# Will this change to a Trainium2 kernel pass its check?

The kernel runs 3 model parts in a row (qwen306, citri, f5) on the 8 cores of one Trainium2 chip. It is written with Tile and Bass and kept as a source tree under src/, which a build step joins into one file. The check builds it, runs it in the instruction-level simulator with the race detector on, and compares the outputs with a reference. The source before the change passes.

## The change

~~~diff
--- a/src/qwen306/attention.py
+++ b/src/qwen306/attention.py
@@ -4,7 +4,7 @@
 from src.qwen306.qkv import STEPS, Qkv
 ORDER = (0, 1, 2, 3, 4, 5, 7, 6)
 EARLY = 4
-BESIDE = {8: 2, 9: 3, 10: 3}
+BESIDE = {9: 2, 10: 3, 11: 3}
 def place_of(q, i):
     if i in A_TILES:
         j = 2 * (i - 3)
@@ -29,7 +29,7 @@
             keys = x.ev_r[ORDER[u // 2]]
             if u < 2 * EARLY:
                 return ar.bank(7 * (u % 2)), (keys, a.exp.get(u - 2), x.ev_t[7])
-            return ar.psum[u % 2], (keys, a.exp.get(u - 2), a.exp.get(u - 3), x.ev_r[7], x.ev_q[7])
+            return ar.psum[u % 2], (keys, a.exp.get(u - 2), a.exp.get(u - 3), x.ev_r[7], x.ev_q[7], x.ev_q[6])
         a = Attention(k, s, [i + 1 for i in ORDER], q, 64, scores, collect, room, lambda u: u < 2 * EARLY or 7 in x.ev_r)
         units = a.run()
         for t in range(STEPS):
--- a/src/qwen306/plan.py
+++ b/src/qwen306/plan.py
@@ -15,7 +15,8 @@
     "t1": (38400, [P, 2, 384], BF16),
     "t2": (39936, [P, 2, 384], BF16),
     "rop": (41472, [P, 2, 384], BF16),
-    "junkx": (43008, [P, 1024], BF16),
+    "junkx0": (43008, [P, 1024], BF16),
+    "junkx1": (16384, [P, 1024], BF16),
     "junk": (28672, [P, 2, 384], BF16),
     "stat": (45056, [P, 128], F32),
     "qkT": (45568, [P, 3, 1024], BF16),
--- a/src/qwen306/qkv.py
+++ b/src/qwen306/qkv.py
@@ -2,15 +2,15 @@
 from src.qwen306.config import D, EPS, HEAD, KT, SCALE, TILES
 from src.qwen306.plan import QKV
 ALU, ACT = mybir.AluOpType, mybir.ActivationFunctionType
-STEPS = TILES + 3
-TURN_X, TURN_HEADS, PROJECT = (0, 7), 1, (2, 3)
+STEPS = TILES + 4
+TURN_X, TURN_HEADS, PROJECT = (0, 7), 1, (2, 3, 4)
 class Qkv:
     def __init__(self, k, s):
         self.k, self.s, st = k, s, k.q["stat"]
         self.ssx, self.ex, self.rx, self.eex = (st[:, 8 * i : 8 * i + 8] for i in range(4))
         self.ssh = st[:, 32:56].rearrange("p (i h) -> p i h", h=3)
         self.w, self.scaled = {n: k.stream.use(s, f"w{n}")[0].t for n, _, _ in QKV}, {}
-        self.pe_t, self.ev_t, self.pe_q, self.ev_q, self.roped, self.pe_r, self.ev_r, self.rstd, self.qk, self.ee = ({} for _ in range(10))
+        self.pe_t, self.ev_t, self.pe_q, self.ev_q, self.roped, self.pe_r, self.ev_r, self.rstd, self.qk, self.ee, self.sums, self.head_r = ({} for _ in range(12))
     def step(self, t):
         if t < TILES:
             self.turn_x(t)
@@ -20,14 +20,14 @@
             self.project(t - 1)
         if t < TILES:
             self.row_stats(t)
-        if 1 <= t <= TILES:
-            self.normed(t - 1)
+        if 2 <= t < TILES + 2:
+            self.normed(t - 2)
         if t == 2:
             self.rope_tables()
-        if 2 <= t < TILES + 2:
-            self.rotate(t - 2)
-        if t >= 3:
-            self.turn_heads(t - 3)
+        if 3 <= t < TILES + 3:
+            self.rotate(t - 3)
+        if t >= 4:
+            self.turn_heads(t - 4)
     def turn_x(self, i):
         nc, q, s = self.k.nc, self.k.q, self.s
         bank = self.k.arena.bank16(TURN_X[i % 2])
@@ -39,9 +39,13 @@
         self.ev_t[i] = s.dve(nc.vector.tensor_copy(q["xT"][:, i % 4].rearrange("p k n -> p (k n)"), bank))
     def row_stats(self, i):
         nc, q, s = self.k.nc, self.k.q, self.s
-        s.act.need(self.rstd.get(i - 1))
-        a = s.act(nc.scalar.activation(q["junkx"][:], q[f"xin{i}"][:], ACT.Square, accum_out=self.ssx[:, i : i + 1]))
         col = lambda ap: ap[:, i : i + 1]
+        x, junk, who = q[f"xin{i}"][:], q[f"junkx{i % 2}"][:], (s.act, s.dve)[i % 2]
+        who.need(self.rstd.get(i - 2))
+        if i % 2:
+            a = s.dve(nc.vector.scalar_tensor_tensor(out=junk, in0=x, scalar=1.0, in1=x, op0=ALU.mult, op1=ALU.mult, accum_out=col(self.ssx)))
+        else:
+            a = s.act(nc.scalar.activation(junk, x, ACT.Square, accum_out=col(self.ssx)))
         s.pool.need(a)
         a = s.pool(nc.gpsimd.tensor_scalar(out=col(self.ex), in0=col(self.ssx), scalar1=1.0 / D, scalar2=EPS, op0=ALU.mult, op1=ALU.add))
         s.pool.need(a)
@@ -69,25 +73,26 @@
         s.ends_at(self.tables, q["gain"], q["cos"], q["sin"])
     def project(self, i):
         nc, q, s = self.k.nc, self.k.q, self.s
-        acc, r = self.k.arena.bank(PROJECT[i % 2]), self.ssh[:, i, :]
-        s.pe.need(self.ev_t[i], self.ev_q.get(i - 2))
+        acc, r = self.k.arena.bank(PROJECT[i % 3]), self.ssh[:, i, :]
+        s.pe.need(self.ev_t[i], self.ev_q.get(i - 3))
         for name, at, n in QKV:
             s.pe.need(self.scaled[name])
             for kk in range(KT):
                 m = nc.tensor.matmul(acc[:, at : at + n], q["xT"][:, i % 4, kk, :], self.w[name][:, n * kk : n * kk + n], start=kk == 0, stop=kk == KT - 1)
         self.pe_q[i] = s.pe(m)
-        s.act.need(self.pe_q[i], self.ev_q.get(i - 2))
+        s.act.need(self.pe_q[i], self.sums.get(i - 2))
         for h in range(3):
             sums = s.act(nc.scalar.activation(q["junk"][:, i % 2, 128 * h : 128 * h + 128], acc[:, 128 * h : 128 * h + 128], ACT.Square, accum_out=r[:, h : h + 1]))
+        self.sums[i] = sums
         s.pool.need(sums, self.ee.get(i))
         m = s.pool(nc.gpsimd.tensor_scalar(out=r, in0=r, scalar1=1.0 / HEAD, scalar2=self.eex[:, i : i + 1], op0=ALU.mult, op1=ALU.add))
         s.pool.need(m)
         s.pool.need(s.pool(nc.gpsimd.tensor_tensor(out=r, in0=r, in1=self.k.consts.minus_half[:].to_broadcast([128, 3]), op=ALU.pow)))
-        self.head_r = s.pool(nc.gpsimd.tensor_scalar(out=r[:, 2:3], in0=r[:, 2:3], scalar1=SCALE, scalar2=None, op0=ALU.mult))
+        self.head_r[i] = s.pool(nc.gpsimd.tensor_scalar(out=r[:, 2:3], in0=r[:, 2:3], scalar1=SCALE, scalar2=None, op0=ALU.mult))
     def normed(self, i):
         nc, q, s = self.k.nc, self.k.q, self.s
-        acc = self.k.arena.bank(PROJECT[i % 2])
-        s.act.need(self.head_r, self.roped.get(i - 2))
+        acc = self.k.arena.bank(PROJECT[i % 3])
+        s.act.need(self.head_r[i], self.roped.get(i - 2))
         for h in range(3):
             cut = slice(128 * h, 128 * h + 128)
             self.qk[i] = s.act(nc.scalar.activation(q["qk"][:, i % 2, cut], acc[:, cut], ACT.Identity, scale=self.ssh[:, i, h : h + 1]))
@@ -123,6 +128,6 @@
         for i in range(TILES):
             s.ends_at(self.roped[i], q[f"xin{i}"])
         s.ends_at(self.pe_q[7], q["xT"])
-        s.ends_at(self.roped[7], *(q[n] for n in ("qk", "ropeA", "ropeB", "t1", "t2", "junk", "junkx")), self.k.consts.minus_half)
+        s.ends_at(self.roped[7], *(q[n] for n in ("qk", "ropeA", "ropeB", "t1", "t2", "junk", "junkx0", "junkx1")), self.k.consts.minus_half)
         s.ends_at(self.pe_r[7], q["rop"])
 
~~~

## Review

The diff moves normed, rotate and turn_heads one step later, gives PROJECT three banks, and splits junkx into two tiles, junkx1 at offset 16384. This look opens lines 1-80 of src/qwen306/qkv.py, the file with most hunks: which waits guard each tile and bank there before the change?

~~~text
$ cat -n src/qwen306/qkv.py | sed -n '1,80p'
1	from concourse import mybir
2	from src.qwen306.config import D, EPS, HEAD, KT, SCALE, TILES
3	from src.qwen306.plan import QKV
4	ALU, ACT = mybir.AluOpType, mybir.ActivationFunctionType
5	STEPS = TILES + 3
6	TURN_X, TURN_HEADS, PROJECT = (0, 7), 1, (2, 3)
7	class Qkv:
8	    def __init__(self, k, s):
9	        self.k, self.s, st = k, s, k.q["stat"]
10	        self.ssx, self.ex, self.rx, self.eex = (st[:, 8 * i : 8 * i + 8] for i in range(4))
11	        self.ssh = st[:, 32:56].rearrange("p (i h) -> p i h", h=3)
12	        self.w, self.scaled = {n: k.stream.use(s, f"w{n}")[0].t for n, _, _ in QKV}, {}
13	        self.pe_t, self.ev_t, self.pe_q, self.ev_q, self.roped, self.pe_r, self.ev_r, self.rstd, self.qk, self.ee = ({} for _ in range(10))
14	    def step(self, t):
15	        if t < TILES:
16	            self.turn_x(t)
17	        if t == 0:
18	            self.scale_weights()
19	        if 1 <= t <= TILES:
20	            self.project(t - 1)
21	        if t < TILES:
22	            self.row_stats(t)
23	        if 1 <= t <= TILES:
24	            self.normed(t - 1)
25	        if t == 2:
26	            self.rope_tables()
27	        if 2 <= t < TILES + 2:
28	            self.rotate(t - 2)
29	        if t >= 3:
30	            self.turn_heads(t - 3)
31	    def turn_x(self, i):
32	        nc, q, s = self.k.nc, self.k.q, self.s
33	        bank = self.k.arena.bank16(TURN_X[i % 2])
34	        s.pe.need(self.ev_t.get(i - 2))
35	        for kk in range(KT):
36	            m = nc.tensor.transpose(bank[:, 128 * kk : 128 * kk + 128], q[f"xin{i}"][:, kk::8], self.k.consts.ident[:])
37	        self.pe_t[i] = s.pe(m)
38	        s.dve.need(self.pe_t[i], self.pe_q.get(i - 4))
39	        self.ev_t[i] = s.dve(nc.vector.tensor_copy(q["xT"][:, i % 4].rearrange("p k n -> p (k n)"), bank))
40	    def row_stats(self, i):
41	        nc, q, s = self.k.nc, self.k.q, self.s
42	        s.act.need(self.rstd.get(i - 1))
43	        a = s.act(nc.scalar.activation(q["junkx"][:], q[f"xin{i}"][:], ACT.Square, accum_out=self.ssx[:, i : i + 1]))
44	        col = lambda ap: ap[:, i : i + 1]
45	        s.pool.need(a)
46	        a = s.pool(nc.gpsimd.tensor_scalar(out=col(self.ex), in0=col(self.ssx), scalar1=1.0 / D, scalar2=EPS, op0=ALU.mult, op1=ALU.add))
47	        s.pool.need(a)
48	        self.ee[i] = s.pool(nc.gpsimd.tensor_scalar(out=col(self.eex), in0=col(self.ex), scalar1=EPS, scalar2=None, op0=ALU.mult))
49	        self.rstd[i] = s.pool(nc.gpsimd.tensor_tensor(out=col(self.rx), in0=col(self.ex), in1=self.k.consts.minus_half[:], op=ALU.pow))
50	    def scale_weights(self):
51	        nc, q, s = self.k.nc, self.k.q, self.s
52	        for name, _, n in QKV:
53	            for kk in range(KT):
54	                w, g = self.w[name][:, n * kk : n * kk + n], q["ga"][:, kk : kk + 1]
55	                if name == "v":
56	                    m = s.act(nc.scalar.activation(w, w, ACT.Copy, scale=g))
57	                else:
58	                    m = s.dve(nc.vector.tensor_scalar(out=w, in0=w, scalar1=g, scalar2=None, op0=ALU.mult))
59	            self.scaled[name] = m
60	        s.ends_at(self.scaled["k"], q["ga"])
61	    def rope_tables(self):
62	        nc, q, s = self.k.nc, self.k.q, self.s
63	        for kind in range(2):
64	            wide = lambda e: q["gain"][:, 128 * kind + e : 128 * kind + e + 64].unsqueeze(1).to_broadcast([128, 8, 64])
65	            for e in (0, 64):
66	                nc.vector.tensor_tensor(out=q["ropeA"][:, :, kind, e : e + 64], in0=q["cos"][:], in1=wide(e), op=ALU.mult)
67	            nc.vector.scalar_tensor_tensor(out=q["ropeB"][:, :, kind, 0:64], in0=q["sin"][:], scalar=-1.0, in1=wide(64), op0=ALU.mult, op1=ALU.mult)
68	            self.tables = s.dve(nc.vector.tensor_tensor(out=q["ropeB"][:, :, kind, 64:128], in0=q["sin"][:], in1=wide(0), op=ALU.mult))
69	        s.ends_at(self.tables, q["gain"], q["cos"], q["sin"])
70	    def project(self, i):
71	        nc, q, s = self.k.nc, self.k.q, self.s
72	        acc, r = self.k.arena.bank(PROJECT[i % 2]), self.ssh[:, i, :]
73	        s.pe.need(self.ev_t[i], self.ev_q.get(i - 2))
74	        for name, at, n in QKV:
75	            s.pe.need(self.scaled[name])
76	            for kk in range(KT):
77	                m = nc.tensor.matmul(acc[:, at : at + n], q["xT"][:, i % 4, kk, :], self.w[name][:, n * kk : n * kk + n], start=kk == 0, stop=kk == KT - 1)
78	        self.pe_q[i] = s.pe(m)
79	        s.act.need(self.pe_q[i], self.ev_q.get(i - 2))
80	        for h in range(3):
~~~

Lines 14-49 show the step order and row_stats serialised by rstd[i-1] on one junkx; they did not show releases or the later stages. This look reads the rest of src/qwen306/qkv.py: what do normed, rotate and turn_heads wait for, which banks do they use, and where is each tile ended?

~~~text
$ cat -n src/qwen306/qkv.py | sed -n '80,130p'
80	        for h in range(3):
81	            sums = s.act(nc.scalar.activation(q["junk"][:, i % 2, 128 * h : 128 * h + 128], acc[:, 128 * h : 128 * h + 128], ACT.Square, accum_out=r[:, h : h + 1]))
82	        s.pool.need(sums, self.ee.get(i))
83	        m = s.pool(nc.gpsimd.tensor_scalar(out=r, in0=r, scalar1=1.0 / HEAD, scalar2=self.eex[:, i : i + 1], op0=ALU.mult, op1=ALU.add))
84	        s.pool.need(m)
85	        s.pool.need(s.pool(nc.gpsimd.tensor_tensor(out=r, in0=r, in1=self.k.consts.minus_half[:].to_broadcast([128, 3]), op=ALU.pow)))
86	        self.head_r = s.pool(nc.gpsimd.tensor_scalar(out=r[:, 2:3], in0=r[:, 2:3], scalar1=SCALE, scalar2=None, op0=ALU.mult))
87	    def normed(self, i):
88	        nc, q, s = self.k.nc, self.k.q, self.s
89	        acc = self.k.arena.bank(PROJECT[i % 2])
90	        s.act.need(self.head_r, self.roped.get(i - 2))
91	        for h in range(3):
92	            cut = slice(128 * h, 128 * h + 128)
93	            self.qk[i] = s.act(nc.scalar.activation(q["qk"][:, i % 2, cut], acc[:, cut], ACT.Identity, scale=self.ssh[:, i, h : h + 1]))
94	        s.act.need(self.rstd[i])
95	        self.ev_q[i] = s.act(nc.scalar.activation(q["V"][:, i, :], acc[:, 384:512], ACT.Identity, scale=self.rx[:, i : i + 1]))
96	    def rotate(self, i):
97	        nc, q, s = self.k.nc, self.k.q, self.s
98	        s.dve.need(self.tables, self.qk[i])
99	        qk, t1, t2, rop = (q[n][:, i % 2, :] for n in ("qk", "t1", "t2", "rop"))
100	        a, b = q["ropeA"][:, i], q["ropeB"][:, i]
101	        for h0, h1, kind in ((0, 2, 0), (2, 3, 1)):
102	            cut = lambda ap, c0, c1: ap.rearrange("p (h e) -> p h e", e=128)[:, h0:h1, c0:c1]
103	            wide = lambda ap, c0, c1: ap[:, kind : kind + 1, c0:c1].to_broadcast([128, h1 - h0, c1 - c0])
104	            nc.vector.tensor_tensor(out=cut(t1, 0, 128), in0=cut(qk, 0, 128), in1=wide(a, 0, 128), op=ALU.mult)
105	            nc.vector.tensor_tensor(out=cut(t2, 0, 64), in0=cut(qk, 64, 128), in1=wide(b, 0, 64), op=ALU.mult)
106	            m = s.dve(nc.vector.tensor_tensor(out=cut(t2, 64, 128), in0=cut(qk, 0, 64), in1=wide(b, 64, 128), op=ALU.mult))
107	        s.dve.need(m, self.pe_r.get(i - 2))
108	        self.roped[i] = s.dve(nc.vector.tensor_tensor(out=rop, in0=t1, in1=t2, op=ALU.add))
109	    def turn_heads(self, i):
110	        nc, q, s = self.k.nc, self.k.q, self.s
111	        bank = self.k.arena.bank16(TURN_HEADS)[:, 0:384]
112	        s.pe.need(self.roped[i], self.ev_r.get(i - 1))
113	        for h in range(3):
114	            m = nc.tensor.transpose(bank[:, 128 * h : 128 * h + 128], q["rop"][:, i % 2, 128 * h : 128 * h + 128], self.k.consts.ident[:])
115	        self.pe_r[i] = s.pe(m)
116	        mover, dst, src = s.act if i > 5 else s.dve, q["qkT"][:, :, 128 * i : 128 * i + 128], bank.rearrange("p (h n) -> p h n", h=3)
117	        mover.need(self.pe_r[i])
118	        self.ev_r[i] = mover(nc.scalar.copy(dst, src) if i > 5 else nc.vector.tensor_copy(dst, src))
119	    def close(self):
120	        q, s = self.k.q, self.s
121	        for name, _, _ in QKV:
122	            self.k.stream.free(s, f"w{name}", self.pe_q[7])
123	        for i in range(TILES):
124	            s.ends_at(self.roped[i], q[f"xin{i}"])
125	        s.ends_at(self.pe_q[7], q["xT"])
126	        s.ends_at(self.roped[7], *(q[n] for n in ("qk", "ropeA", "ropeB", "t1", "t2", "junk", "junkx")), self.k.consts.minus_half)
127	        s.ends_at(self.pe_r[7], q["rop"])
~~~

Lines 87-118 show normed reading the PROJECT bank as its last user through ev_q, and line 126 ending junkx at roped[7] only. The diff also edits BESIDE and the waits of the score units after the early ones in src/qwen306/attention.py. This look asks: which banks do the early units and psum slots take, and at which step do they start?

~~~text
$ cat -n src/qwen306/attention.py | sed -n '1,75p'
1	from src.common.attend import Attention
2	from src.common.order import Section
3	from src.qwen306.config import A_TILES, B_TILES
4	from src.qwen306.qkv import STEPS, Qkv
5	ORDER = (0, 1, 2, 3, 4, 5, 7, 6)
6	EARLY = 4
7	BESIDE = {8: 2, 9: 3, 10: 3}
8	def place_of(q, i):
9	    if i in A_TILES:
10	        j = 2 * (i - 3)
11	        return q["mixS"][:, 0, j : j + 2, :, :], 2
12	    j = 16 * B_TILES.index(i)
13	    return q["mixS"][:, 1, :, :, j : j + 16], 8
14	def attention(k):
15	    nc, q, c, ar = k.nc, k.q, k.consts, k.arena
16	    with Section(k, "qwen_attention") as s:
17	        x = Qkv(k, s)
18	        def scores(u, acc):
19	            i, h = ORDER[u // 2], u % 2
20	            n = 128 * (i + 1)
21	            for c0 in range(0, n, 512):
22	                c1 = min(c0 + 512, n)
23	                nc.tensor.matmul(acc[:, c0:c1], q["qkT"][:, h, 128 * i : 128 * i + 128], q["qkT"][:, 2, c0:c1], start=True, stop=c1 < n)
24	            return nc.tensor.matmul(acc[:, n - 128 : n], c.ident[:], c.mask[:], start=False, stop=True)
25	        def collect(t, acc):
26	            dst, ns = place_of(q, ORDER[t])
27	            return s.act(nc.scalar.copy(dst, acc.rearrange("p (h s t) -> p s h t", h=2, s=ns)))
28	        def room(u):
29	            keys = x.ev_r[ORDER[u // 2]]
30	            if u < 2 * EARLY:
31	                return ar.bank(7 * (u % 2)), (keys, a.exp.get(u - 2), x.ev_t[7])
32	            return ar.psum[u % 2], (keys, a.exp.get(u - 2), a.exp.get(u - 3), x.ev_r[7], x.ev_q[7])
33	        a = Attention(k, s, [i + 1 for i in ORDER], q, 64, scores, collect, room, lambda u: u < 2 * EARLY or 7 in x.ev_r)
34	        units = a.run()
35	        for t in range(STEPS):
36	            for _ in range(BESIDE.get(t, 0)):
37	                next(units)
38	            x.step(t)
39	        for _ in units:
40	            pass
41	        x.close()
42	        s.ends_at(a.score[15], q["qkT"], c.mask)
43	        s.ends_at(a.out[7], q["mixS"])
~~~

The diff puts junkx1 at offset 16384 in src/qwen306/plan.py. This look asks: which other tiles lie within bytes 16384 to 18432 there, and how are the offsets of live tiles placed against them?

~~~text
$ cat -n src/qwen306/plan.py | sed -n '1,70p'
1	from src.common.arena import BF16, F32, P
2	from src.qwen306.config import GROUPS
3	QKV = (("q", 0, 256), ("k", 256, 128), ("v", 384, 128))
4	TABLE = {
5	    **{f"xin{i}": (2048 * i, [P, 1024], BF16) for i in range(8)},
6	    "xT": (66048, [P, 4, 8, 128], BF16),
7	    "ropeA": (20480, [P, 8, 2, 128], BF16),
8	    "ropeB": (24576, [P, 8, 2, 128], BF16),
9	    "cos": (32768, [P, 8, 64], BF16),
10	    "sin": (33792, [P, 8, 64], BF16),
11	    "gain": (35840, [P, 256], BF16),
12	    "ga16": (36352, [P, 8], BF16),
13	    "ga": (36384, [P, 8], F32),
14	    "qk": (36864, [P, 2, 384], BF16),
15	    "t1": (38400, [P, 2, 384], BF16),
16	    "t2": (39936, [P, 2, 384], BF16),
17	    "rop": (41472, [P, 2, 384], BF16),
18	    "junkx": (43008, [P, 1024], BF16),
19	    "junk": (28672, [P, 2, 384], BF16),
20	    "stat": (45056, [P, 128], F32),
21	    "qkT": (45568, [P, 3, 1024], BF16),
22	    "V": (51712, [P, 8, 128], BF16),
23	    "prob": (0, [P, 2, 2, 1024], BF16),
24	    "probT": (8192, [P, 2, 2048], BF16),
25	    "mixS": (53760, [P, 2, 8, 2, 64], BF16),
26	    "mixA": (57856, [P, 2, 8, 2, 64], BF16),
27	    "xo": (61952, [P, 1024], BF16),
28	    "xoT": (64000, [P, 8, 128], BF16),
29	    "x2T": (0, [P, 8, 128], F32),
30	    "sqT": (16384, [P, 8, 128], BF16),
31	    "h2T": (18432, [P, 8, 128], BF16),
32	    "hidO": (20480, [P, 12, 128], BF16),
33	    "hidP": (23552, [P, 12, 128], BF16),
34	    "h2P": (8576, [P, 8, 128], BF16),
35	    "h2S": (14720, [P, 8, 128], BF16),
36	    "partS": (10624, [P, 8, 128], F32),
37	    "partR": (70144, [P, 8, 128], F32),
38	    "sil": (26624, [P, 2, 512], F32),
39	    "rb": (30720, [P, 128], F32),
40	    "y0T": (31232, [P, 8, 128], BF16),
41	    "y0n": (33280, [P, 1024], BF16),
42	}
43	IN_RING = {"y0all": (33024, [P, 8, 1024], BF16)}
44	def loads(ins):
45	    def cut(k):
46	        return lambda t: t[:].rearrange("p (k n) -> p k n", k=k)
47	    def rows(w):
48	        return w.rearrange("(k p) n -> p k n", p=P)
49	    out = [(f"w{w}", 8 * n, [(cut(8), ins[f"qwen306_w_{w}"].rearrange("(p k) n -> p k n", k=8))]) for w, _, n in QKV]
50	    for j in range(4):
51	        out.append((f"wo{j}", 4096, [(cut(4), rows(ins["qwen306_w_o"][512 * j : 512 * (j + 1), :]))]))
52	    for j in range(GROUPS):
53	        for w in ("gate", "up"):
54	            out.append((f"{w}{j}", 4096, [(cut(8), rows(ins[f"qwen306_w_{w}"][:, 512 * j : 512 * (j + 1)]))]))
55	    for j in range(GROUPS):
56	        out.append((f"down{j}", 4096, [(cut(4), rows(ins["qwen306_w_down"][512 * j : 512 * (j + 1), :]))]))
57	    return out
~~~

src/qwen306/plan.py lines 5-30 show that prob (offset 0) and probT (offset 8192) share bytes with xin0 to xin7, whose odd squares the diff moves to another engine, and that sqT also starts at 16384. Attention is imported from src/common/attend.py. This look asks where Attention, arena banks and Section are defined and who uses psum.

~~~text
$ grep -rnE 'class Attention|class Section|class Arena|def (bank|bank16|ends_at|psum|need|run)\b|TABLE|junkx|psum' src
src/citri/mix.py:61:        s.ends_at(m, ar.psum[1])
src/citri/mix.py:110:        s.ends_at(gelu[2], ar.psum[2])
src/citri/mix.py:111:        s.ends_at(part, t["part"], t["sums"], t["sums16"], ar.psum[3])
src/citri/mix.py:113:        s.ends_at(u[1], ar.psum[0])
src/citri/gate.py:24:    s.ends_at(m, k.arena.psum[0])
src/citri/gate.py:75:            s.ends_at(f5.keep(k, s, 5, mod), ar.psum[2])
src/citri/gate.py:77:        s.ends_at(ex, ar.psum[3])
src/citri/gate.py:88:        s.ends_at(m, t["y1all"], t["y1T"], c.ident, ar.psum[0])
src/citri/plan.py:3:TABLE = {
src/schedule.py:17:    k.q = plan(qplan.TABLE, "q") | plan(qplan.IN_RING, "q", 0)
src/schedule.py:18:    k.t = plan(cplan.TABLE, "c") | plan(cplan.IN_RING, "c", 0)
src/schedule.py:19:    k.f = plan(fplan.TABLE, "f") | plan(fplan.KEPT, "f", KEEP)
src/schedule.py:23:def run(k):
src/qwen306/start.py:35:        s.ends_at(g, k.arena.psum[3])
src/qwen306/mlp.py:35:    s.ends_at(prod[-1], q["sil"], ar.psum[0], ar.psum[1])
src/qwen306/mlp.py:56:            s.ends_at(h[-1], ar.psum[2])
src/qwen306/mlp.py:79:            s.ends_at(out[-1], q["partS"], ar.psum[2])
src/qwen306/mlp.py:93:        s.ends_at(half[-1], q["x2T"], ar.psum[3])
src/qwen306/mlp.py:105:        s.ends_at(out, q["y0n"], ar.psum[0])
src/qwen306/plan.py:4:TABLE = {
src/qwen306/plan.py:18:    "junkx": (43008, [P, 1024], BF16),
src/qwen306/attention.py:32:            return ar.psum[u % 2], (keys, a.exp.get(u - 2), a.exp.get(u - 3), x.ev_r[7], x.ev_q[7])
src/qwen306/qkv.py:43:        a = s.act(nc.scalar.activation(q["junkx"][:], q[f"xin{i}"][:], ACT.Square, accum_out=self.ssx[:, i : i + 1]))
src/qwen306/qkv.py:126:        s.ends_at(self.roped[7], *(q[n] for n in ("qk", "ropeA", "ropeB", "t1", "t2", "junk", "junkx")), self.k.consts.minus_half)
src/common/norm.py:24:    s.ends_at(m, rs, diag, c.ones, c.ones32, c.ident32, c.minus_half, k.arena.psum[bank // 2])
src/common/warm.py:6:        s.ends_at(s.pe(m), k.arena.warm, k.arena.psum[bank // 2])
src/common/arena.py:8:class Arena:
src/common/arena.py:15:        self.psum = [nc.alloc_psum_tensor(f"pair{i}", [P, 1024], F32) for i in range(4)]
src/common/arena.py:26:    def bank(self, i):
src/common/arena.py:27:        return self.psum[i // 2][:, (i % 2) * 512 : (i % 2 + 1) * 512]
src/common/arena.py:28:    def bank16(self, i):
src/common/order.py:12:    def need(self, *marks):
src/common/order.py:17:class Section:
src/common/order.py:35:    def ends_at(self, mark, *tensors):
src/common/consts.py:63:        s.ends_at(mark, self.cols[page], self.rows[page], self.ident, self.kit.arena.psum[bank // 2])
src/common/attend.py:3:class Attention:
src/common/attend.py:13:        return self.k.arena.psum[u % 2], (self.exp.get(u - 2),)
src/common/attend.py:59:    def run(self):
src/common/attend.py:78:        self.s.ends_at(self.exp[2 * n - 1], ar.psum[0], ar.psum[1])
src/common/attend.py:79:        self.s.ends_at(self.mixed[last], ar.psum[2])
(46 lines in all)
~~~

src/common/arena.py lines 26-27 map bank i to half of psum[i // 2], so PROJECT bank 4 is the first half of psum[2], and src/common/attend.py line 79 ends psum[2] for its own use. This look asks: which banks do exp, prob transposes and the mixed output use, which waits do they carry, and in what order does run yield?

~~~text
$ cat -n src/common/attend.py | sed -n '1,80p'
1	from src.common.softmax import RowStats, exp_rows, normalize
2	from src.common.warm import warm
3	class Attention:
4	    def __init__(self, k, s, keys, tensors, stats, scores, collect, room=None, ahead=lambda u: True, dve_brings=lambda t: False, idle=0):
5	        self.k, self.s, self.keys = k, s, keys
6	        self.prob, self.probT, self.v, self.stat = (tensors[n] for n in ("prob", "probT", "V", "stat"))
7	        self.emit, self.collect, self.room, self.ahead, self.dve_brings, self.idle = scores, collect, room or self.pairs, ahead, dve_brings, idle
8	        self.rows = RowStats(self.stat[:, stats:], 2 * len(keys))
9	        self.score, self.exp, self.norm, self.turned, self.back, self.mixed, self.out, self.acc, self.chunks = ({} for _ in range(9))
10	    def p(self, u):
11	        return self.prob[:, u // 2 % 2, u % 2, 0 : 128 * self.keys[u // 2]]
12	    def pairs(self, u):
13	        return self.k.arena.psum[u % 2], (self.exp.get(u - 2),)
14	    def scores(self, u):
15	        self.acc[u], ready = self.room(u)
16	        self.s.pe.need(*ready)
17	        self.score[u] = self.s.pe(self.emit(u, self.acc[u]))
18	    def softmax(self, u):
19	        acc = self.acc[u][:, 0 : 128 * self.keys[u // 2]]
20	        self.exp[u] = exp_rows(self.k, self.s, self.rows, u, acc, self.p(u), self.score[u], self.turned.get(u // 2 - 2))
21	    def normalize(self, t):
22	        self.norm[t] = normalize(self.k, self.s, self.rows, 2 * t, [self.p(2 * t), self.p(2 * t + 1)], [self.exp[2 * t], self.exp[2 * t + 1]])
23	    def turn(self, t):
24	        s, chunks = self.s, []
25	        s.pe.need(self.norm[t])
26	        for b in range(0, self.keys[t], 4):
27	            bank = self.k.arena.bank16(4 + b // 4)
28	            s.pe.need(*(self.back[o][b // 4] for o in (t - 1, t - 2) if o in self.back and len(self.back[o]) > b // 4))
29	            for kt in range(b, min(b + 4, self.keys[t])):
30	                for h in range(2):
31	                    at = 256 * (kt - b) + 128 * h
32	                    m = self.k.nc.tensor.transpose(bank[:, at : at + 128], self.prob[:, t % 2, h, 128 * kt : 128 * kt + 128], self.k.consts.ident[:])
33	            chunks.append(s.pe(m))
34	        warm(self.k, s, self.idle, 7)
35	        self.turned[t], self.chunks[t] = chunks[-1], chunks
36	    def bring(self, t):
37	        nc, s, self.back[t] = self.k.nc, self.s, []
38	        for b in range(0, self.keys[t], 4):
39	            on_dve = b == 0 and (self.dve_brings(t) or t > len(self.keys) - 3)
40	            mover = s.dve if on_dve else s.act
41	            mover.need(self.chunks[t][b // 4], self.mixed.get(t - 2))
42	            end = min(b + 4, self.keys[t])
43	            dst, src = self.probT[:, t % 2, 256 * b : 256 * end], self.k.arena.bank16(4 + b // 4)[:, 0 : 256 * (end - b)]
44	            self.back[t].append(mover(nc.vector.tensor_copy(dst, src) if on_dve else nc.scalar.copy(dst, src)))
45	    def values(self, t):
46	        s, acc = self.s, self.k.arena.bank(6)[:, 0:256]
47	        s.pe.need(*self.back[t], self.out.get(t - 1))
48	        for kt in range(self.keys[t]):
49	            m = self.k.nc.tensor.matmul(acc, self.v[:, kt, :], self.probT[:, t % 2, 256 * kt : 256 * kt + 256], start=kt == 0, stop=kt == self.keys[t] - 1)
50	        self.mixed[t] = s.pe(m)
51	        warm(self.k, s, self.idle, 7)
52	        s.act.need(self.mixed[t])
53	        self.out[t] = self.collect(t, acc)
54	    def behind(self, t, h):
55	        if t > 0:
56	            self.turn(t - 1) if h else self.normalize(t - 1)
57	        if t > 1:
58	            self.values(t - 2) if h else self.bring(t - 2)
59	    def run(self):
60	        n = len(self.keys)
61	        for u in range(2 * n):
62	            for v in (u, u + 1):
63	                if v < 2 * n and v not in self.score and (v == u or self.ahead(v)):
64	                    self.scores(v)
65	            self.softmax(u)
66	            self.behind(u // 2, u % 2)
67	            yield u
68	        self.normalize(n - 1)
69	        self.bring(n - 2)
70	        self.turn(n - 1)
71	        self.bring(n - 1)
72	        self.values(n - 2)
73	        self.values(n - 1)
74	        ar, last = self.k.arena, n - 1
75	        self.s.ends_at(self.turned[last], self.prob, self.k.consts.ident)
76	        self.s.ends_at(self.mixed[last], self.probT, self.v)
77	        self.s.ends_at(self.norm[last], self.stat)
78	        self.s.ends_at(self.exp[2 * n - 1], ar.psum[0], ar.psum[1])
79	        self.s.ends_at(self.mixed[last], ar.psum[2])
80	        self.s.ends_at(self.out[last], ar.psum[3])
~~~

The grep placed Section and need in src/common/order.py. This look asks: what does need emit, and what does ends_at record?

~~~text
$ cat -n src/common/order.py | sed -n '1,70p'
1	from typing import NamedTuple
2	class Mark(NamedTuple):
3	    lane: object
4	    n: int
5	class Lane:
6	    def __init__(self, engine, sem):
7	        self.engine, self.sem, self.n, self.seen = engine, sem, 0, {}
8	    def __call__(self, inst):
9	        inst.then_inc(self.sem, 1)
10	        self.n += 1
11	        return Mark(self, self.n)
12	    def need(self, *marks):
13	        for m in marks:
14	            if m is not None and self.seen.get(m.lane, 0) < m.n:
15	                self.engine.wait_ge(m.lane.sem, m.n)
16	                self.seen[m.lane] = m.n
17	class Section:
18	    def __init__(self, kit, name):
19	        self.kit, self.name, nc = kit, name, kit.nc
20	        self.pe = Lane(nc.tensor, kit.sems["pe"])
21	        self.act = Lane(nc.scalar, kit.sems["act"])
22	        self.dve = Lane(nc.vector, kit.sems["dve"])
23	        self.pool = Lane(nc.gpsimd, kit.sems["pool"])
24	        self.sp = Lane(nc.sync, kit.sems["sp"])
25	        self.dmas, self.ends, self.done = {}, {}, {}
26	    def __enter__(self):
27	        self.guard = self.kit.tc.tile_critical(name=self.name, done=self.done)
28	        self.guard.__enter__()
29	        return self
30	    def dma(self, sem, out, in_, engine=None):
31	        lane = self.dmas.setdefault(id(sem), Lane(None, sem))
32	        (engine or self.kit.nc.sync).dma_start(out=out, in_=in_).then_inc(sem, 16)
33	        lane.n += 16
34	        return Mark(lane, lane.n)
35	    def ends_at(self, mark, *tensors):
36	        for t in tensors:
37	            self.ends[id(t)] = (t, mark)
38	    def __exit__(self, *exc):
39	        if exc[0] is None:
40	            for t, mark in self.ends.values():
41	                self.done.setdefault((mark.lane.sem, mark.n), []).append(t[:])
42	            for lane in (self.pe, self.act, self.dve, self.pool, self.sp, *self.dmas.values()):
43	                if lane.n:
44	                    self.done.setdefault((lane.sem, lane.n), [])
45	        return self.guard.__exit__(*exc)
~~~

The same grep placed Arena at line 8 of src/common/arena.py. This look asks: how does Arena allocate SBUF tiles by offset?

~~~text
$ cat -n src/common/arena.py | sed -n '1,60p'
1	from concourse import mybir
2	BF16, F32 = mybir.dt.bfloat16, mybir.dt.float32
3	P = 128
4	RING = 126 * 1024
5	KEEP = RING
6	WORK = KEEP + 8192
7	TOTAL = 207 * 1024
8	class Arena:
9	    def __init__(self, nc, stack):
10	        self.nc = nc
11	        self.base = (nc.sbuf_base + 31) // 32 * 32
12	        stack.enter_context(nc.sbuf_tensor("arena", [P, TOTAL], mybir.dt.uint8))
13	        self.placed = {}
14	        self.warm = self.at("warm", [P, 512], BF16, KEEP + 4480)
15	        self.psum = [nc.alloc_psum_tensor(f"pair{i}", [P, 1024], F32) for i in range(4)]
16	    def at(self, name, shape, dtype, offset):
17	        size = 4 if dtype == F32 else 2
18	        for n in shape[1:]:
19	            size *= n
20	        assert offset + size <= TOTAL, (name, offset, size)
21	        t = self.nc.alloc_sbuf_tensor_at(name, list(shape), dtype, offset=self.base + offset)
22	        self.placed[name] = t
23	        return t
24	    def plan(self, table, prefix, base=WORK):
25	        return {n: self.at(f"{prefix}_{n}", shape, dtype, base + off) for n, (off, shape, dtype) in table.items()}
26	    def bank(self, i):
27	        return self.psum[i // 2][:, (i % 2) * 512 : (i % 2 + 1) * 512]
28	    def bank16(self, i):
29	        return self.bank(i).bitcast(BF16)
~~~

The three results: one counting semaphore per engine, need waits on marks already issued, bank 4 is first reused by turn(0) at unit 3 behind norm[0], and the Arena places plans at overlapping offsets without an overlap check of its own. Open hazards: bytes 16384-18432, bank 4 at section entry, accum_out on the vector engine. This look asks: which tiles in src with offsets below 20000 could cover junkx1?

~~~text
$ grep -rnE ': \((1[0-9]{4}|[0-9]{1,4})( [^,]*)?, |\.(at|plan)\(|accum_out|k\.q\b.*=|tile_critical' src
src/citri/config.py:10:WARM = {"halo": 26, "square": 4, "power": 4, "norm": 7, "gate": (5, 6)}
src/citri/plan.py:6:    "xc0": (4096, [P, 6, 96], BF16),
src/citri/plan.py:7:    **{f"xc1{i}": (5248 + 192 * i, [P, 96], BF16) for i in range(6)},
src/citri/plan.py:8:    "eS": (6400, [P, 2, EDGE], BF16),
src/citri/plan.py:9:    "eA": (6624, [P, 18, EDGE], BF16),
src/citri/plan.py:10:    "uf": (8576, [P, 6, 92], F32),
src/citri/plan.py:11:    "cen": (10784, [P, 6, 92], F32),
src/citri/plan.py:13:    "nrm": (14112, [P, 6, 92], F32),
src/citri/plan.py:16:    "yb": (16384, [P, 6, 92], F32),
src/citri/plan.py:17:    "x1": (18592, [P, 6, 92], F32),
src/schedule.py:17:    k.q = plan(qplan.TABLE, "q") | plan(qplan.IN_RING, "q", 0)
src/schedule.py:20:    k.stream.plan(qplan.loads(k.ins))
src/schedule.py:21:    k.stream.plan(cplan.loads(k.ins), cplan.ELSEWHERE)
src/schedule.py:22:    k.stream.plan(fplan.loads(k.ins))
src/qwen306/plan.py:5:    **{f"xin{i}": (2048 * i, [P, 1024], BF16) for i in range(8)},
src/qwen306/plan.py:23:    "prob": (0, [P, 2, 2, 1024], BF16),
src/qwen306/plan.py:24:    "probT": (8192, [P, 2, 2048], BF16),
src/qwen306/plan.py:29:    "x2T": (0, [P, 8, 128], F32),
src/qwen306/plan.py:30:    "sqT": (16384, [P, 8, 128], BF16),
src/qwen306/plan.py:31:    "h2T": (18432, [P, 8, 128], BF16),
src/qwen306/plan.py:34:    "h2P": (8576, [P, 8, 128], BF16),
src/qwen306/plan.py:35:    "h2S": (14720, [P, 8, 128], BF16),
src/qwen306/plan.py:36:    "partS": (10624, [P, 8, 128], F32),
src/qwen306/qkv.py:43:        a = s.act(nc.scalar.activation(q["junkx"][:], q[f"xin{i}"][:], ACT.Square, accum_out=self.ssx[:, i : i + 1]))
src/qwen306/qkv.py:81:            sums = s.act(nc.scalar.activation(q["junk"][:, i % 2, 128 * h : 128 * h + 128], acc[:, 128 * h : 128 * h + 128], ACT.Square, accum_out=r[:, h : h + 1]))
src/common/arena.py:14:        self.warm = self.at("warm", [P, 512], BF16, KEEP + 4480)
src/common/arena.py:25:        return {n: self.at(f"{prefix}_{n}", shape, dtype, base + off) for n, (off, shape, dtype) in table.items()}
src/common/stream.py:20:            item.t = self.kit.arena.at(f"w_{name}", [P, cols], BF16, item.at)
src/common/order.py:27:        self.guard = self.kit.tc.tile_critical(name=self.name, done=self.done)
src/common/softmax.py:11:    return s.act(k.nc.scalar.activation(p, scores, ACT.Exp, bias=col(st.nm), accum_out=col(st.total)))
src/f5/plan.py:3:    "turn": (5504, [P, P], BF16),
src/f5/plan.py:4:    "cosT": (6144, [P, 512], BF16),
src/f5/plan.py:5:    "sinT": (7168, [P, 512], BF16),
src/f5/plan.py:19:    "xb": (0, [P, 8, 64], F32),
src/f5/plan.py:20:    "cen": (2048, [P, 8, 64], F32),
src/f5/plan.py:21:    "nrm": (4096, [P, 8, 64], F32),
src/f5/plan.py:22:    "sq": (6144, [P, 8, 64], BF16),
src/f5/plan.py:23:    "hS": (7168, [P, 8, 64], BF16),
src/f5/plan.py:24:    "hA": (8192, [P, 8, 8, 64], BF16),
src/f5/plan.py:25:    "qb": (16384, [P, 3, 512], BF16),
~~~

The grep shows that yb (src/citri/plan.py line 16) and qb (src/f5/plan.py line 25) start at 16384 too, beside sqT; lines 17 to 19 of src/schedule.py place the tables. Whether yb or qb are live during qwen_attention is open. This look asks: in which order do the sections run, and what precedes and follows attention?

~~~text
$ cat -n src/schedule.py | sed -n '1,60p'
1	from src.citri import gate as citri_gate
2	from src.citri import halo
3	from src.citri import plan as cplan
4	from src.citri.mix import mix
5	from src.common.arena import KEEP
6	from src.common.exchange import exchange
7	from src.f5 import attention as f5_attention
8	from src.f5 import mlp as f5_mlp
9	from src.f5 import plan as fplan
10	from src.qwen306 import mlp as qmlp
11	from src.qwen306 import plan as qplan
12	from src.qwen306.attention import attention
13	from src.qwen306.oproj import own_x
14	from src.qwen306.start import start, turn_vectors, vectors
15	def plans(k):
16	    plan = k.arena.plan
17	    k.q = plan(qplan.TABLE, "q") | plan(qplan.IN_RING, "q", 0)
18	    k.t = plan(cplan.TABLE, "c") | plan(cplan.IN_RING, "c", 0)
19	    k.f = plan(fplan.TABLE, "f") | plan(fplan.KEPT, "f", KEEP)
20	    k.stream.plan(qplan.loads(k.ins))
21	    k.stream.plan(cplan.loads(k.ins), cplan.ELSEWHERE)
22	    k.stream.plan(fplan.loads(k.ins))
23	def run(k):
24	    plans(k)
25	    qwen(k)
26	    citri(k)
27	    f5(k)
28	def qwen(k):
29	    q = k.q
30	    start(k)
31	    own_x(k)
32	    k.stream.fill("down2")
33	    vectors(k)
34	    halves = [tuple(q[n][:, h].rearrange("p r h t -> p r (h t)") for n in ("mixA", "mixS")) for h in range(2)]
35	    with exchange(k, q["mixA"][:]) as x:
36	        attention(k)
37	        x.all_to_all(halves, "R p S f -> S p R f")
38	    turn_vectors(k)
39	    qmlp.own_pass(k)
40	    qmlp.partner_pass(k)
41	    with exchange(k, k.t["eA"][:]) as x:
42	        qmlp.finish(k)
43	        halo.edges(k)
44	        halo.gather(k, x)
45	def citri(k):
46	    mix(k, 0, "fup1")
47	    citri_gate.gate(k, 0, "fdown0")
48	    mix(k, 1, None)
49	    citri_gate.gate(k, 1, "fdown3")
50	def f5(k):
51	    f = k.f
52	    with exchange(k, f["hA"][:]) as x:
53	        f5_attention.enter(k)
54	        x.all_gather((f["hA"][:].rearrange("p r k t -> p r (k t)"), f["hS"][:].rearrange("p k t -> p (k t)"), "R p f -> S p R f"), hold=True)
55	    citri_gate.turn_out(k)
56	    with exchange(k, f["mA"][:]) as x:
57	        f5_attention.attention(k)
58	        x.all_to_all([(f["mA"][:], f["mS"][:])], "R p S t -> S p R t")
59	    halves = [(f[f"y2all{i}"][:], f[f"y2n{i}"][:]) for i in range(2)]
60	    with exchange(k, *(out for out, _ in halves), stream="out", sems=2) as x:
~~~

src/schedule.py lines 25-27 and 30-36 run qwen before citri and f5, with start, own_x and vectors ahead of attention; that result did not show what lies at 16384. Line 21 passes cplan.ELSEWHERE, placing weights off the ring. This look asks: where does ELSEWHERE place them, and where are sqT, h2S, yb and qb touched?

~~~text
$ grep -rnE 'ELSEWHERE|"sqT"|"yb"|"qb"|"h2S"|: \([A-Z]|\* i,|item\.at|junkx|^def (start|vectors|own_x)|^def exp_rows|^def normalize|s\.dve\(.*normalize|mark = s|return s\.' src
src/citri/gate.py:17:    return s.pe(m)
src/citri/gate.py:23:        m = s.act(k.nc.scalar.activation(k.t["yb"][:, i, 0:n], y, ACT.Identity, bias=k.consts.col(f"b_down{b}", i)))
src/citri/gate.py:71:                x1 = s.dve(nc.vector.scalar_tensor_tensor(out=out, in0=t["yb"][:, i, 0:n], scalar=t["gate"][:, i : i + 1], in1=x, op0=ALU.mult, op1=ALU.add))
src/citri/gate.py:78:        s.ends_at(x1, *(t[x] for x in ("pool", "pool16", "lsh", "z16", "gate", "yb", "x1")), c.cols[1], c.cols[2])
src/citri/plan.py:7:    **{f"xc1{i}": (5248 + 192 * i, [P, 96], BF16) for i in range(6)},
src/citri/plan.py:16:    "yb": (16384, [P, 6, 92], F32),
src/citri/plan.py:32:ELSEWHERE = {"cup12": WORK + 36864, "cdown10": WORK + 43008}
src/citri/halo.py:34:        y = t["yb"][:, i : i + 3, c0 : c0 + 2]
src/main.py:6:    spec = {f"qwen306_w_{n}": (None, EIGHT) for n in "qkv"}
src/main.py:7:    spec |= {"qwen306_w_gate": (None, "hbm"), "qwen306_w_up": (None, "hbm"), "qwen306_w_down": ("hbm", None)}
src/main.py:8:    spec |= {f"f5_w_{n}": (None, EIGHT) for n in ("q", "k", "v", "mod")}
src/main.py:9:    return spec | {f"f5_b_{n}": (EIGHT,) for n in ("q", "k", "v", "mod")}
src/schedule.py:21:    k.stream.plan(cplan.loads(k.ins), cplan.ELSEWHERE)
src/qwen306/start.py:5:def start(k):
src/qwen306/start.py:42:def vectors(k):
src/qwen306/mlp.py:59:                m = s.act(nc.scalar.copy(flat(q["h2S"][:, b : b + 4, :]), flat(q["h2T"][:, b : b + 4, :])))
src/qwen306/mlp.py:60:            s.ends_at(m, q["h2S"])
src/qwen306/mlp.py:65:        x.to_partner(q["h2P"][:], q["h2S"][:])
src/qwen306/plan.py:5:    **{f"xin{i}": (2048 * i, [P, 1024], BF16) for i in range(8)},
src/qwen306/plan.py:18:    "junkx": (43008, [P, 1024], BF16),
src/qwen306/plan.py:30:    "sqT": (16384, [P, 8, 128], BF16),
src/qwen306/plan.py:35:    "h2S": (14720, [P, 8, 128], BF16),
src/qwen306/attention.py:27:            return s.act(nc.scalar.copy(dst, acc.rearrange("p (h s t) -> p s h t", h=2, s=ns)))
src/qwen306/qkv.py:43:        a = s.act(nc.scalar.activation(q["junkx"][:], q[f"xin{i}"][:], ACT.Square, accum_out=self.ssx[:, i : i + 1]))
src/qwen306/qkv.py:126:        s.ends_at(self.roped[7], *(q[n] for n in ("qk", "ropeA", "ropeB", "t1", "t2", "junk", "junkx")), self.k.consts.minus_half)
src/qwen306/oproj.py:5:def own_x(k):
src/qwen306/oproj.py:18:    return s.act(nc.scalar.copy(q["xoT"][:].rearrange("p k n -> p (k n)"), ar.bank16(4)))
src/qwen306/oproj.py:38:            sq.append(s.act(nc.scalar.activation(part("sqT"), part("x2T"), ACT.Square)))
src/qwen306/oproj.py:42:    mean = mean_over_width(k, s, acc, [q["sqT"][:, i, :] for i in range(KT)], [sq[0], sq[0], sq[1], sq[2]])
src/qwen306/oproj.py:53:    s.ends_at(mean, q["sqT"], c.ones)
src/common/norm.py:8:    return s.pe(m)
src/common/stream.py:7:        self.at = self.t = self.sem = self.mark = self.section = self.freed = None
src/common/stream.py:16:            item.at, item.sem = elsewhere.get(name), self.sems[len(self.order) % SEMS]
src/common/stream.py:17:            if item.at is None:
src/common/stream.py:18:                item.at = self.head if self.head + 2 * cols <= RING else 0
src/common/stream.py:19:                self.head = item.at + (2 * cols + 31) // 32 * 32
src/common/stream.py:20:            item.t = self.kit.arena.at(f"w_{name}", [P, cols], BF16, item.at)
src/common/stream.py:23:        end = item.at + 2 * item.cols
src/common/stream.py:24:        return [o for o in self.order[: self.order.index(item)] if o.at < end and item.at < o.at + 2 * o.cols]
src/common/stream.py:37:                item.mark = s.dma(item.sem, view(item.t), src, engine)
(54 lines in all)
~~~

ELSEWHERE (src/citri/plan.py line 32) starts at WORK + 36864, clear of junkx1; the printed users of sqT, h2S and yb sit in sections after attention, though 40 of 54 lines were printed, so qb did not show. Open: accum_out on scalar_tensor_tensor, new in src. This look asks: does the library accept it, and does it sum or accumulate onto old contents?

~~~text
$ grep -rnE 'def scalar_tensor_tensor|[Ss]calar_?[Tt]ensor_?[Tt]ensor.*accum|accum_out.*(sum|add|reduc|overwr|zero|accumul|op1)|(sum|reduc|overwr|accumul).*accum_out' lib/concourse
(library or docs, not printed)
~~~

The last result lists scalar_tensor_tensor at bass_primitives_rust.pyi:607, but its accum_out semantics were not shown; line 993 of bass.py names a reduction by op1, without showing for which instruction. That point stays open. Does the changed kernel pass the check?

## Verdict

1. The change delays normed, rotate and turn_heads by one step, gives projections banks 2, 3, 4, and alternates row squares between ACT and DVE.
2. Bank 4: project(i) waits ev_q[i-3]. Attention reuses it in turn(0) (attend.py:27), after scores(2) waited exp(0) (attention.py:30-31). That ACT exp follows ev_q[5] in program order. Before project(2), PE waits scaled["v"] and ev_t[2], which follow earlier ACT and DVE work. Banks 2 and 3 keep ev_q[7], which covers ev_q[6].
3. Slots: junk waits sums[i-2], each junkx waits rstd[i-2], qk waits roped[i-2], rop waits pe_r[i-2]; these marks exist when needed. head_r is now kept per tile.
4. prob over xin1 and xin3: early scores wait ev_t[7], issued on DVE after those squares. xin7 lies in probT columns reached by slot 1 only with more than four key blocks, at t=5, behind ev_r[5], after its square.
5. junkx1 covers 16384-18432, between probT and ropeA; roped[7] follows its last write on DVE. sqT is written in oproj.py:38; yb belongs to citri, qb to f5, both run later.
6. Waits name marks already issued, so no cycle; BESIDE shifts with STEPS, and keys exist.
7. Heaviest, open: whether accum_out sums rather than reducing by op1. A sum is likely, so a pass is likely.

Forecast: passes.

## The check

~~~text
tile_stack_qwen306_citri_f5.py: 30 modules, 1590 lines
Relative error of output 0 in the simulator: 2.907e-03
Relative error of output 1 in the simulator: 3.428e-03
Relative error of output 2 in the simulator: 4.257e-03
1 passed
~~~

## What the pass rests on

The check passed, so all three outputs agree with the reference; the output does not show which guard mattered. Candidate: the PE wait on ev_q[i-3] in project, which alone is seen to separate project(3) from normed(0) in bank 2. This look asks: where does the library name RaceCondition?

~~~text
$ grep -rnE 'RaceCondition|race_detect|happens.before|vector.clock' lib/concourse
(library or docs, not printed)
~~~

The candidate is the wait on ev_q in project of src/qwen306/qkv.py, now with three banks. This look asks: which lines of the changed file carry ev_q or PROJECT, and in which does the wait stand?

~~~text
$ grep -rnE 'ev_q|PROJECT|pe\.need' src/qwen306
src/qwen306/mlp.py:19:            s.pe.need(loaded, *([silu[j - 2], prod[j - 2]] if j > 1 else []))
src/qwen306/mlp.py:23:                    s.pe.need(ready[kk])
src/qwen306/mlp.py:43:            s.pe.need(item[kk // 4][1], ready[kk // 4])
src/qwen306/mlp.py:97:            s.pe.need(y[kk // 2])
src/qwen306/attention.py:32:            return ar.psum[u % 2], (keys, a.exp.get(u - 2), a.exp.get(u - 3), x.ev_r[7], x.ev_q[7], x.ev_q[6])
src/qwen306/qkv.py:6:TURN_X, TURN_HEADS, PROJECT = (0, 7), 1, (2, 3, 4)
src/qwen306/qkv.py:13:        self.pe_t, self.ev_t, self.pe_q, self.ev_q, self.roped, self.pe_r, self.ev_r, self.rstd, self.qk, self.ee, self.sums, self.head_r = ({} for _ in range(12))
src/qwen306/qkv.py:34:        s.pe.need(self.ev_t.get(i - 2))
src/qwen306/qkv.py:76:        acc, r = self.k.arena.bank(PROJECT[i % 3]), self.ssh[:, i, :]
src/qwen306/qkv.py:77:        s.pe.need(self.ev_t[i], self.ev_q.get(i - 3))
src/qwen306/qkv.py:79:            s.pe.need(self.scaled[name])
src/qwen306/qkv.py:94:        acc = self.k.arena.bank(PROJECT[i % 3])
src/qwen306/qkv.py:100:        self.ev_q[i] = s.act(nc.scalar.activation(q["V"][:, i, :], acc[:, 384:512], ACT.Identity, scale=self.rx[:, i : i + 1]))
src/qwen306/qkv.py:117:        s.pe.need(self.roped[i], self.ev_r.get(i - 1))
src/qwen306/oproj.py:28:            s.pe.need(need[kk // 4][1])
src/qwen306/oproj.py:39:            s.pe.need(x2[-1])
src/qwen306/oproj.py:41:    s.pe.need(xo)
~~~

src/qwen306/qkv.py line 77 holds the wait in the changed file; race_detector.pyi lines 41-44 name RaceCondition and a subclass for PSUM bank conflicts, without showing how order is judged. This patch drops ev_q from line 77 and leaves the three banks as they are. Does the check then report a conflict between project and normed?

Line 77 of src/qwen306/qkv.py makes PE wait for ev_q[i-3], the last ACT read of a projection bank by normed, before project(i) overwrites that bank. Three banks in turn are safe only through it: ev_t[3] stands on DVE before any rotate, so it carries no order with normed(0), and turn_heads later waits only for older tiles. Without the wait, project(3) on PE and the ACT reads of bank 2 by normed(0) are unordered, so a data race should be reported.

~~~diff
--- a/src/qwen306/qkv.py
+++ b/src/qwen306/qkv.py
@@ -74,7 +74,7 @@
     def project(self, i):
         nc, q, s = self.k.nc, self.k.q, self.s
         acc, r = self.k.arena.bank(PROJECT[i % 3]), self.ssh[:, i, :]
-        s.pe.need(self.ev_t[i], self.ev_q.get(i - 3))
+        s.pe.need(self.ev_t[i])
         for name, at, n in QKV:
             s.pe.need(self.scaled[name])
             for kk in range(KT):
~~~

The build should pass, and the simulator run should end with a RaceCondition or its PSUM bank subclass, between a PE matmul of project and an ACT read by normed in a PROJECT bank, first likely bank 2.

~~~text
tile_stack_qwen306_citri_f5.py: 30 modules, 1590 lines
E   concourse.bass_interp.WorkerRaceCondition: Worker process crashed during simulation: 1 (exit code 1), 2 (exit code 1), 3 (exit code 1), 4 (exit code 1), 5 (exit code 1), 6 (exit code 1), 7 (exit code 1), 8 (exit code 1)
E   Worker 1 raised bass_rust.PsumBankConflict: PSUM bank conflict (core 0): PE WRITE(pair1) and the earlier Activation READ(pair1) both use PSUM bank 2, partitions 0-31, and nothing orders them: the earlier instruction is Activation instruction #27 and engine PE is only synchronized with Activation instructions through #15. Two engines may not access one 2048-byte PSUM bank within the same 32-partition quadrant at the same time, reads included and whether or not their bytes overlap (here partitions 0-127 on Activation and 0-127 on PE): the bank is one single-ported RAM per partition and the hardware does not arbitrate. On trn2 the NEFF runs to completion and NRT reports TRAINIUM_NC_ERROR_TYPE_PSUM_COLLISION (NRT_EXEC_COMPLETED_WITH_ERR, code 1004), a colliding read can return corrupted data and a colliding Activation or DVE write is mostly dropped; measured for every pairing of a PE write, an Activation read or write and a DVE read or write in one block, clean across quadrants and across banks. Order the two with a semaphore wait, or put them on different banks. (neuron-cc's schedul
E   Prior Instruction I-570 : ACT Activation out=[dt.bfloat16@timed_kernel/q_V_136_set:[[1024, 128], [1, 128]]] in=[dt.float32@pair1_set+384:[[1024, 128], [1, 128]], 0, dt.float32@timed_kernel/q_stat_134_set+16:[[128, 128], [1, 1]], 0] func=ActivationFunctionType.Identity  update:S[lane_act]++1 layer=timed_kernel
E   Current Instruction I-659 :  PE Matmult wait:S[lane_dve]>=34 out=[dt.float32@pair1_set:[[1024, 128], [1, 256]]] in=[dt.bfloat16@timed_kernel/w_wq_229_set:[[2048, 128], [1, 256]], dt.bfloat16@timed_kernel/q_xT_119_set+3072:[[4096, 128], [1, 128]]] start_tensor_calc=True stop_tensor_calc=False tile_size=(128, 128) tile_position=(0, 0)  layer=timed_kernel
E   Prior READ AP: PhysicalAccessPattern(ap=[[1024, 128], [1, 128]], offset=384, dtype=dt.float32, dynamic_ap_info=None, memref='pair1', memsetref='pair1_set', shape_register=None, bass_ap=None)
E   Current WRITE AP: PhysicalAccessPattern(ap=[[1024, 128], [1, 256]], offset=0, dtype=dt.float32, dynamic_ap_info=None, memref='pair1', memsetref='pair1_set', shape_register=None, bass_ap=None)
E   Prior Instruction Traceback:
E     File "test_sim_stack_qwen306_citri_f5.py", line 1161, in test_tile_stack_qwen306_citri_f5
E       _rtest()
E     File "test_sim_stack_qwen306_citri_f5.py", line 867, in test_tile_stack_qwen306_citri_f5
E       _ret = tile_stack_qwen306_citri_f5_kernel(tc, ins, outs)
E     File "src/main.py:12, in tile_stack_qwen306_citri_f5_kernel
E       schedule__run(common_kit__Kit(tc, ins, outs, stack))
E     File "src/schedule.py:25, in schedule__run
E       schedule__qwen(k)
E     File "src/schedule.py:36, in schedule__qwen
E       qwen306_attention__attention(k)
E     File "src/qwen306/attention.py:38, in qwen306_attention__attention
E       x.step(t)
E     File "src/qwen306/qkv.py:24, in step
E       self.normed(t - 2)
E     File "src/qwen306/qkv.py:100, in normed
E       self.ev_q[i] = s.act(nc.scalar.activation(q["V"][:, i, :], acc[:, 384:512], qwen306_qkv__ACT.Identity, scale=self.rx[:, i : i + 1]))
E   Current Instruction Traceback:
E     File "test_sim_stack_qwen306_citri_f5.py", line 1161, in test_tile_stack_qwen306_citri_f5
E       _rtest()
E     File "test_sim_stack_qwen306_citri_f5.py", line 867, in test_tile_stack_qwen306_citri_f5
E       _ret = tile_stack_qwen306_citri_f5_kernel(tc, ins, outs)
E     File "src/main.py:12, in tile_stack_qwen306_citri_f5_kernel
E       schedule__run(common_kit__Kit(tc, ins, outs, stack))
E     File "src/schedule.py:25, in schedule__run
E       schedule__qwen(k)
E     File "src/schedule.py:36, in schedule__qwen
E       qwen306_attention__attention(k)
E     File "src/qwen306/attention.py:38, in qwen306_attention__attention
E       x.step(t)
E     File "src/qwen306/qkv.py:20, in step
E       self.project(t - 1)
E     File "src/qwen306/qkv.py:81, in project
E       m = nc.tensor.matmul(acc[:, at : at + n], q["xT"][:, i % 4, kk, :], self.w[name][:, n * kk : n * kk + n], start=kk == 0, stop=kk == qwen306_config__KT - 1)
E   (The other workers' errors are in this exception's `raised`, and on stderr.)
1 failed
~~~

## Why

In src/qwen306/qkv.py the changed kernel takes projections through banks 2, 3 and 4, and project(i) makes PE wait for ev_q[i-3], the mark on normed's last ACT read of the bank's previous tile. Dropping that wait alone ended the run in PsumBankConflict on bank 2: a PE matmul of project and the earlier ACT read in normed that fills V, with nothing ordering them. With the wait the changed kernel passed. The runs do not isolate the junkx0/junkx1 split, the squares on DVE, the waits on sums and rstd, or the reuse of bank 4 by turn. Before and after the change, project held while its ev_q wait reached back as many tiles as PROJECT has banks; with three banks it failed once that wait was gone.

Read before the verdict: src/qwen306/qkv.py:1-80, src/qwen306/qkv.py:80-130, src/qwen306/attention.py:1-75, src/qwen306/plan.py:1-70, src/common/attend.py:1-80, src/common/order.py:1-70, src/common/arena.py:1-60, src/schedule.py:1-60.
